# Will this change to a Trainium2 kernel pass its check?

The kernel runs 4 model parts in a row (falcon, t5enc, olmo, t5dec) on the 8 cores of one Trainium2 chip. It is written with Tile and Bass and kept as a source tree under src/, which a build step joins into one file. The check builds it, runs it in the instruction-level simulator with the race detector on, and compares the outputs with a reference. The source before the change passes.

## The change

~~~diff
--- a/src/falcon/down.py
+++ b/src/falcon/down.py
@@ -51,7 +51,7 @@
             relay.wait(k.nc.scalar, "pe", 1)
             relay.step("act", k.nc.scalar.copy(part[:], acc[:, :width]))
     deps = [*k.hid_ready[s], *k.ready_down[i]]
-    pe = k.op(f"{tag}.{i}.{lo}", {"pe": (mm_us(width, KF), k.scoped(tag, section))}, deps, 50 + s, opens=bank)
+    pe = k.others_done = k.op(f"{tag}.{i}.{lo}", {"pe": (mm_us(width, KF), k.scoped(tag, section))}, deps, 50 + s, opens=bank)
     copied = k.op(f"{tag}.{i}.{lo}.copy", {"act": (act_us(width), lambda: None)}, [pe], 9, closes=[pe])
     arrived = _to_distance(k, s, i, cut, part, copied)
     add = lambda: k.nc.vector.tensor_tensor(rest[:, cut], rest[:, cut], k.recv[s][:, i - 1, cut], ALU.add)
@@ -64,7 +64,7 @@
     def send():
         columns_to_all(k.ex, f"rows{s}", k.rows[s][:], k.final[s][:], group="rows")
         k.ex.arrive(f"rows{s}")
-    a = k.send(f"rows{s}", send, [ready], 5, 12.0)
+    a = k.rows_done[s] = k.send(f"rows{s}", send, [ready], 5, 12.0)
     _plan_store(k, s, slice(0, DC), a)
 def _plan_store(k, s, cut, arrived):
     pairs = []
--- a/src/falcon/stages.py
+++ b/src/falcon/stages.py
@@ -14,7 +14,7 @@
         super().__init__(prog, "falcon", plan(), BANKS)
 def up_to_hidden(k):
     k.w_up, k.ready_up, k.w_down, k.ready_down = {}, {}, {}, {}
-    k.hid, k.hid_ready, k.up_read = {}, {}, {}
+    k.hid, k.hid_ready, k.up_read, k.rows_done = {}, {}, {}, {}
     k.h_mid = k.tile("h_mid", [P, 8, KD // 4 * P], key="h", plus=8 * KB)
     k.h_in = k.tile("h_in", [P, 8, KD // 2 * P])
     k.mix_in = [k.tile(f"mix_in{s}", [P, 8, 2, P], key="mix_in", plus=s * 4 * KB) for s in range(NS)]
@@ -47,12 +47,13 @@
     plan_load_w_down(k, 0, k.up_read[3][1:2], 2.0)
     k.planner.run()
     k.ex.settle_all()
-def down_and_rows(k, guest):
+def down_and_rows(k, guest, first_x):
     k.rows = [k.tile(f"rows{s}", [P, 8, DC], key="rows", plus=s * 8 * KB) for s in range(NS)]
     k.final = [k.tile(f"final{s}", [P, DC], key="mix_src", plus=s * KB) for s in range(NS - 1)]
     k.final.append(k.rows[NS - 1][:, 0, :])
     k.recv = [k.tile(f"recv{s}", [P, 3, DC], key="recv", plus=s * 3 * KB) for s in range(NS)]
     k.ex.open(27, [*k.recv, *k.rows])
+    k.prog.next_x = NextX([k.rows[i // 2][:, block(i % 2, 4), :].rearrange("p r f -> p (r f)") for i in range(6)])
     guest(k, k.up_read[NS - 1][3])
     for s in range(NS):
         for lo, width, ready in plan_down(k, s):
@@ -60,7 +61,7 @@
                 plan_rows_to_all(k, s, ready)
             else:
                 plan_rows_to_rank0(k, s, lo, width, ready)
+    first_x(k, [k.others_done, k.rows_done[0]])
     k.planner.run()
     k.ex.settle_all()
-    k.prog.next_x = NextX([k.rows[i // 2][:, block(i % 2, 4), :].rearrange("p r f -> p (r f)") for i in range(6)])
 
--- a/src/schedule.py
+++ b/src/schedule.py
@@ -7,7 +7,7 @@
 LAYERS = {"falcon": falcon.Falcon, "t5enc": t5enc.Encoder, "olmo": olmo.Decoder, "t5dec": t5dec.CrossDecoder}
 STAGES = (
     ("falcon", falcon.up_to_hidden),
-    ("falcon", falcon.down_and_rows, ("t5enc", t5enc.plan_early)),
+    ("falcon", falcon.down_and_rows, ("t5enc", t5enc.plan_early), ("t5enc", t5enc.plan_first_x)),
     ("t5enc", t5enc.start),
     ("t5enc", t5enc.attention),
     ("t5enc", t5enc.hidden, ("olmo", olmo.load_half), ("t5dec", t5dec.load_source)),
@@ -20,6 +20,7 @@
     ("olmo", olmo.output_projection, ("t5dec", t5dec.fill)),
     ("t5dec", t5dec.early),
     ("olmo", olmo.hidden),
+    ("t5dec", t5dec.early_rest),
     ("olmo", olmo.down_and_rows, ("t5dec", t5dec.fill)),
     ("t5dec", t5dec.load_behind_x),
     ("t5dec", t5dec.self_attention, ("olmo", olmo.last_sums), ("olmo", olmo.last_rows)),
--- a/src/t5dec/stages.py
+++ b/src/t5dec/stages.py
@@ -36,8 +36,10 @@
     units(st, UNITS_OLMO[place])
 def early(st):
     st.stream.load(square(st, "wcv") + first_loads(st) + square(st, "wq"))
+def early_rest(st):
+    st.stream.load(square(st, "wk"))
 def load_behind_x(st):
-    st.stream.load(square(st, "wk") + square(st, "wv") + square(st, "wo"), gate=st.prog.next_x.rows)
+    st.stream.load(square(st, "wv") + square(st, "wo") + square(st, "wcq"), gate=st.prog.next_x.rows)
 def landing_zones(st):
     names = ("mix1_all", "u1_all", "u2_all")
     st.mix1_all, st.u1_all, st.u2_all = (st.tile(name, [P, KD, T]) for name in names)
@@ -83,8 +85,7 @@
     st.x1, sq1 = project_residual(st, "o", "wo", parts, x0, x0g, g_c, send_u1)
     units(st, UNITS_C[0])
     st.ex.exchange("q1", st.rows1[:], square_row(st, "o", sq1)[:], ROWS)
-    rest = square(st, "wcq") + ffn(st, 2) + ffn(st, 3) + w_down(st, DOWN_AHEAD)
-    st.stream.load(rest, gate=[st.u1_all[:], st.rows1[:]])
+    st.stream.load(ffn(st, 2) + ffn(st, 3) + w_down(st, DOWN_AHEAD), gate=[st.u1_all[:], st.rows1[:]])
     st.x1g = gained_residual(st, "x1g", st.x1, g_m)
     units(st, UNITS_C[1])
     st.ex.settle("shared")
--- a/src/t5enc/plan.py
+++ b/src/t5enc/plan.py
@@ -21,7 +21,7 @@
 PB = SN + N_SN * T * 4
 PT = PB + N_PB * T * 2
 BANKS = dict(pt=(0, 1), o=2, s=(4, 6))
-RINGS = dict(start=(4, 5, 2, 3, 0, 1, 6, 7), attention=(3,), hand_over=(4, 5, 6, 7, 3), ffn=range(8))
+RINGS = dict(start=(2, 3, 0, 1, 6, 7, 4, 5), attention=(3,), hand_over=(4, 5, 6, 7, 3), ffn=range(8))
 def plan():
     fixed = {name: at * KB for name, at in SBUF.items()}
     for i in range(6):
@@ -74,11 +74,10 @@
     t = lambda name, shape, dtype=BF16: e.tile(name, [P, *shape], dtype)
     e.v, e.ssqcol, e.colf = t("v", [NT, HEADS, DH + 1]), e.tiles("ssqcol", 2, [P, 32]), t("colf", [32], F32)
     e.ssq = [t(f"ssq_in{n}", [8 * 32 * len(group)]) for n, group in enumerate(SSQ_GROUPS)]
-    e.flip, e.g_af = t("flip", [P]), t("g_af", [KD], F32)
+    e.flip, e.g_af, e.xt = t("flip", [P]), t("g_af", [KD], F32), t("xt", [KD, T])
 def start_tiles(e):
     t = lambda name, shape, dtype=BF16: e.tile(name, [P, *shape], dtype)
-    e.x = e.prog.next_x.rows
-    e.xt, e.junk = (e.tile(name, shape) for name, shape in (("xt", [P, KD, T]), ("junk", [P, D])))
+    e.junk = t("junk", [D])
     e.qt, e.kt = (e.tile(name, [P, 2, T]) for name in ("qt", "kt"))
     e.rb, e.xres, e.xs = t("rb", [T], F32), t("xres", [2, T]), t("xs", [NT, CW])
     e.mixq, e.mixt = e.tiles("mixq", 2, [P, CW]), e.tiles("mixt", 2, [P, 2 * P])
--- a/src/t5enc/qkv.py
+++ b/src/t5enc/qkv.py
@@ -6,17 +6,21 @@
 def keep_busy(e, n):
     keep_warm(e.nc, n, e.next_bank()[:, :], e.const.zeros)
 def transpose_x(e, i):
-    nc = e.nc
+    views = [e.next_bank()[:].bitcast(BF16).rearrange("p (b t) -> p b t", t=P) for _ in range(2)]
+    turn_slots(e.nc, views, e.x[i], e.const.ident[:])
+    for evacuate in evacuations_x(e, i, lambda: views):
+        evacuate()
+def evacuations_x(e, i, views):
     acts = 4 if i < 2 else 2
-    views = [e.next_bank()[:].bitcast(BF16).rearrange("p (b t) -> p b t", t=P) for _ in range(2)]
-    turn_slots(nc, views, e.x[i], e.const.ident[:])
-    def scale(lo, hi):
-        gained(nc, e.xt[:, lo:hi, block(i)], views[lo // 8][:, lo % 8 : lo % 8 + hi - lo, :], e.g_a[:, lo:hi])
-    scale(0, 8)
-    for j in range(8, 8 + acts):
-        gain = e.g_af[:, j : j + 1]
-        nc.scalar.activation(out=e.xt[:, j, block(i)], in_=views[1][:, j - 8, :], func=ACTF.Copy, scale=gain)
-    scale(8 + acts, 16)
+    def act():
+        for j in range(8, 8 + acts):
+            gain = e.g_af[:, j : j + 1]
+            e.nc.scalar.activation(out=e.xt[:, j, block(i)], in_=views()[1][:, j - 8, :], func=ACTF.Copy, scale=gain)
+    def dve():
+        for lo, hi in ((0, 8), (8 + acts, 16)):
+            ps = views()[lo // 8][:, lo % 8 : lo % 8 + hi - lo, :]
+            gained(e.nc, e.xt[:, lo:hi, block(i)], ps, e.g_a[:, lo:hi])
+    return act, dve
 def row_stats(e, i):
     square_sums(e.nc, e.junk[:], e.x[i], e.ssx[:, i : i + 1])
     rstd_of(e, e.ssx[:, i : i + 1], e.rstd[:, i : i + 1], e.split[:, 2 * i : 2 * i + 2])
--- a/src/t5enc/stages.py
+++ b/src/t5enc/stages.py
@@ -1,9 +1,10 @@
-from src.common.config import CW, KD, P, block
+from src.common.config import BF16, CW, KD, P, block
 from src.common.constants import zero_one
 from src.common.exchange import BY_SENDER
 from src.common.handover import NextX, own_columns
 from src.common.order import run
-from src.common.planner import dve_us
+from src.common.pe import turn_slots
+from src.common.planner import Later, dve_us, mm_us
 from src.common.program import Layer
 from src.t5enc.attention import attend, normalize, scores, softmax, transpose_mix, transpose_p
 from src.t5enc.config import DH, NF, NT, N_HID, N_NEXT, N_SEND, T
@@ -12,7 +13,9 @@
 from src.t5enc.plan import (
     RINGS, attention_tiles, early_tiles, ffn_tiles, plan, plan_first_loads, rest_loads, start_tiles,
 )
-from src.t5enc.qkv import first_k, keep_busy, project_qk, project_v, row_broadcast, row_stats, scale_qk, transpose_x
+from src.t5enc.qkv import (
+    evacuations_x, first_k, keep_busy, project_qk, project_v, row_broadcast, row_stats, scale_qk, transpose_x,
+)
 class Encoder(Layer):
     def __init__(self, prog):
         super().__init__(prog, "t5enc", plan())
@@ -22,8 +25,18 @@
 def plan_early(e, host, after):
     early_tiles(e)
     loaded = plan_first_loads(e, host, after)
-    host.op("t5enc.constants", {"dve": (0.5 + dve_us(KD), lambda: constants(e))}, [loaded["g_a"]], prio=95)
+    e.has_gain = host.op("t5enc.constants", {"dve": (0.5 + dve_us(KD), lambda: constants(e))}, [loaded["g_a"]], prio=95)
     host.op("t5enc.late_constants", {"pool": (4.0, lambda: late_constants(e))}, [loaded["w_v"]], prio=95)
+def plan_first_x(e, host, after):
+    e.x = e.prog.next_x.rows
+    both = Later(lambda: host.tagged("st", (P, KD, P), BF16, name="first_x"))
+    def turn():
+        t = both.open()
+        turn_slots(e.nc, [t[:, block(n, 8), :] for n in range(2)], e.x[0], e.const.ident[:])
+    pe = host.op("t5enc.T0", {"pe": (mm_us(P, KD), turn)}, [*after, e.has_gain], prio=52, opens="st")
+    act, dve = evacuations_x(e, 0, lambda: [both[:, block(n, 8), :] for n in range(2)])
+    a = host.op("t5enc.T0.act", {"act": (1.2, act)}, [pe], prio=52)
+    host.op("t5enc.T0.dve", {"dve": (1.7, dve)}, [pe, a], prio=52, closes=[pe])
 def constants(e):
     nc = e.nc
     for col in (*e.ssqcol, e.colf):
@@ -88,12 +101,12 @@
         "V": lambda b: project_v(e, b)(),
     }
 START = """
-    T0 U0 T1 U1 B1 K0 T2 R0 K1 E0 R1 U2 E1 T3 K2 R2 E2 U3 T4 K3 R3 U4 E3 T5 K4 R4 K5 E4 U5
+    U0 T1 U1 B1 K0 T2 R0 K1 E0 R1 U2 E1 T3 K2 R2 E2 U3 T4 K3 R3 U4 E3 T5 K4 R4 K5 E4 U5
     R5 E5 Q0 V0
 """
 ATTENTION = """
     S0 Q2 S1 Q1 P0 V5 S2 V1 P1 V4 S3 V3 P2 S4 V2 P3 S5 A0 Q3 A1 N0 P4 M0 A2 P5 S6 Q4 S7 A3 N1
-    Q5 P6 M1 S8 A4 Y0 P7 A5 S9 N2 O0 P8 A6 X0 S10 H1 A7 M2 N3 P9 S11 O1
+    Q5 P6 M1 S8 A4 Y0 P7 A5 S9 N2 P8 A6 O0 X0 S10 H1 A7 M2 N3 P9 S11 O1
 """
 HAND_OVER = """
     A8 M3 A9 N4 P10 Y3 P11 X1 M4 A10 A11 F0.0 N5 O2 O3 M5
~~~

## Review

The diff moves xt from start_tiles to early_tiles in src/t5enc/plan.py and writes it during falcon.down_and_rows. Where is xt placed, and how does RINGS use the memory?

~~~text
$ cat -n src/t5enc/plan.py | sed -n '1,80p'
1	from concourse import bass
2	from src.common.arena import X_AT, Plan
3	from src.common.config import BF16, CW, D, F32, KB, KD, P, block
4	from src.common.stream import Load, by_blocks, by_rows
5	from src.t5enc.config import (
6	    DH, FC, HEADS, NB, NF, NT, N_HID, N_NEXT, N_PB, N_PT, N_SEND, N_SN, N_XY, SSQ_GROUPS, STRIP, T,
7	)
8	SBUF = dict(
9	    w_g=0,
10	    strips=20,
11	    w_u=56,
12	    w_o=76, qt=84, kt=87,
13	    w_k=92, w_q=100, w_v=108,
14	    xt=116,
15	    w_d=164,
16	)
17	MIX = 92 * KB
18	HID = (116 * KB, 126 * KB, 92 * KB, 102 * KB)
19	XYRAW = 136 * KB
20	SN = X_AT["olmo"]
21	PB = SN + N_SN * T * 4
22	PT = PB + N_PB * T * 2
23	BANKS = dict(pt=(0, 1), o=2, s=(4, 6))
24	RINGS = dict(start=(4, 5, 2, 3, 0, 1, 6, 7), attention=(3,), hand_over=(4, 5, 6, 7, 3), ffn=range(8))
25	def plan():
26	    fixed = {name: at * KB for name, at in SBUF.items()}
27	    for i in range(6):
28	        fixed |= {f"xy{i}": X_AT["t5enc"] + 4 * KB * i, f"mix{i}": MIX + 4 * KB * i, f"rows{i}": SN + 4 * KB * i}
29	        fixed[f"hid_all{i}"] = HID[i % N_HID]
30	    fixed |= {f"sn{n}": SN + T * 4 * n for n in range(N_SN)}
31	    fixed |= {f"pb{n}": PB + T * 2 * n for n in range(N_PB)}
32	    fixed |= {f"pt{n}": PT + T * 2 * n for n in range(N_PT)}
33	    fixed |= {"junk": PT, "xyraw": XYRAW}
34	    at = 20 * KB
35	    for names, size in (
36	        (("gu0", "gu1", "gu2"), 4 * P), (("gl0", "gl1", "gl2"), 2 * P), (("rb2_0", "rb2_1"), 4 * P),
37	        (("hid0", "hid1", "hid2"), 10 * P), (("sst0", "sst1"), 512),
38	        ([f"outp{n}" for n in range(NT)], 2 * CW),
39	    ):
40	        for name in names:
41	            fixed[name], at = at, at + size
42	    fixed |= {"g_a": 204 * KB, "own": X_AT["olmo own"]}
43	    rest = [(204 * KB + 32, 204 * KB + 896), (184 * KB, 189 * KB), (90 * KB, 92 * KB)]
44	    return Plan(fixed, [(189 * KB, 204 * KB), *rest], BANKS)
45	def plan_first_loads(e, host, after):
46	    halves = e.filled_parts("w_k", 2, [P, 8, CW], lambda n: by_rows(e.ins["w_k"])[:, block(n, 8), :], "w_k")
47	    g_a = e.filled("g_a", [P, KD], e.ins["g_a"][:].rearrange("(p j) -> p j", p=P))
48	    w_q, w_v = (e.filled(name, [P, KD, CW], by_rows(e.ins[name])) for name in ("w_q", "w_v"))
49	    e.w_k, e.g_a, e.w_q, e.w_v = [one.tile for one in halves], g_a.tile, w_q.tile, w_v.tile
50	    order = dict(w_k0=(0.5, halves[0]), w_k1=(0.5, halves[1]), g_a=(0.01, g_a), w_q=(1.0, w_q), w_v=(1.0, w_v))
51	    return {
52	        name: host.load(f"t5enc.{name}", mbytes, [one], [after], prio=55) for name, (mbytes, one) in order.items()
53	    }
54	def weight(e, which, k, cols):
55	    return e.w_k[k // 8][:, k % 8, cols] if which == "w_k" else {"w_q": e.w_q, "w_v": e.w_v}[which][:, k, cols]
56	def rest_loads(e):
57	    ins = e.ins
58	    strip = lambda h: bass.AP(ins["pos_bias"], h * NB, [[1, P], [1, STRIP]])
59	    loads = e.filled_parts("strip", HEADS, [P, STRIP], strip, "strips")
60	    e.bias = [one.tile for one in loads]
61	    e.g_m = e.tile("g_m", [P, 2])
62	    with e.nc.allow_non_contiguous_dma(reason="256 gains, 2 per partition"):
63	        e.stream.load([*loads, Load(e.g_m, ins["g_m"][:].rearrange("(m p) -> p m", p=P))])
64	    rows = ins["w_o"][:, :].rearrange("(r p j) n -> p r j n", p=P, j=2)
65	    loads = [e.filled("w_o", [P, KD, CW], rows, lambda t: t[:].rearrange("p (r j) n -> p r j n", j=2))]
66	    halves = lambda key, k, n, name: e.filled_parts(
67	        key, 2, [P, k, n], lambda half: by_blocks(ins[name][block(half, k * P), :]), key
68	    )
69	    w_g, w_u, w_d = halves("w_g", 8, FC, "w_gate"), halves("w_u", 8, FC, "w_up"), halves("w_d", 4 * NF, CW, "w_down")
70	    e.stream.load([*loads, w_g[0], w_u[0], w_g[1], w_u[1], *w_d])
71	    e.w_o = loads[0].tile
72	    e.w_g, e.w_u, e.w_d = ([one.tile for one in w] for w in (w_g, w_u, w_d))
73	def early_tiles(e):
74	    t = lambda name, shape, dtype=BF16: e.tile(name, [P, *shape], dtype)
75	    e.v, e.ssqcol, e.colf = t("v", [NT, HEADS, DH + 1]), e.tiles("ssqcol", 2, [P, 32]), t("colf", [32], F32)
76	    e.ssq = [t(f"ssq_in{n}", [8 * 32 * len(group)]) for n, group in enumerate(SSQ_GROUPS)]
77	    e.flip, e.g_af = t("flip", [P]), t("g_af", [KD], F32)
78	def start_tiles(e):
79	    t = lambda name, shape, dtype=BF16: e.tile(name, [P, *shape], dtype)
80	    e.x = e.prog.next_x.rows
~~~

src/t5enc/plan.py line 14 puts xt at 116 KB; its own layer's w_k, w_q, w_v lie from 92 KB, and RINGS holds bank lists. Which falcon tiles, by src/falcon/plan.py, lie over 116 KB and beyond, and which PSUM banks does falcon's tag st own?

~~~text
$ cat -n src/falcon/plan.py | sed -n '1,60p'
1	from src.common.arena import X_AT, Plan
2	from src.common.config import KB
3	SBUF = dict(
4	    w_up0=0, w_up1=16,
5	    x_late=0,
6	    h_in=16,
7	    w_o=32, mix_in=48,
8	    h2=64,
9	    x2=80,
10	    mix_src=88,
11	    x=92, xn=100, h=108, w_qkv=124, v=148, ka=153, qa=161, pt=169, mix=181, junk=182,
12	    w_up2=92, w_up3=108,
13	    w_down1=124, w_down2=140, recv=156, part=168, rest=181,
14	)
15	BANKS = dict(acc=(0, 1), s0=(2,), s1=(3,), st=(4,), pv=(6, 7))
16	def plan():
17	    fixed = {name: at * KB for name, at in SBUF.items()}
18	    return Plan({**fixed, "rows": X_AT["t5enc"]}, [(189 * KB, 204 * KB)])
~~~

The diff edits src/falcon/down.py around lines 51 to 67. Which op is the last to assign k.others_done, and what does it read?

~~~text
$ cat -n src/falcon/down.py | sed -n '1,80p'
1	from src.common.config import ALU, F32, KB, P
2	from src.common.handover import columns_to_all, store_rows, to_rank0
3	from src.common.pe import accumulate
4	from src.common.planner import Later, act_us, dve_us, mm_us
5	from src.common.routes import ALL_ENGINES, NEAR_ENGINES, lanes_to_rank0, to_distance
6	from src.falcon.config import DC, KF, NS
7	def _down_order(s):
8	    if s < NS - 1:
9	        return [(i, 0, DC) for i in (1, 2, 3, 0)]
10	    others = lambda lo, n: [(i, lo, n) for i in (1, 2, 3)]
11	    own = [(0, lo, P) for lo in range(0, DC, P)]
12	    return [*others(0, 256), own[0], *others(256, 128), *others(384, 128), *own[1:]]
13	def plan_down(k, s):
14	    rest = k.tile(f"rest{s}", [P, DC], F32, key="rest", plus=s * 2 * KB)
15	    sum_base = lambda: k.nc.vector.tensor_tensor(rest[:], k.x2[s][:], k.b_down[:], ALU.add)
16	    base = k.op(f"down{s}.base", {"dve": (0.6, k.scoped(f"down{s}", sum_base))}, [k.hid_ready[s][0]], 50 + s)
17	    got, done = {c: base for c in range(0, DC, P)}, []
18	    for n, (i, lo, width) in enumerate(_down_order(s)):
19	        bank, cut, columns = ("acc", "s0", "acc", "s1")[n % 4], slice(lo, lo + width), range(lo, lo + width, P)
20	        if s == NS - 1 and not i:
21	            bank = "pv" if lo < 2 * P else "acc"
22	        so_far = {got[c] for c in columns}
23	        if i:
24	            got.update(dict.fromkeys(columns, _plan_other(k, s, i, cut, bank, rest, so_far)))
25	        else:
26	            done.append((lo, width, _plan_own(k, s, cut, bank, rest, so_far)))
27	    return done
28	def _matmuls(k, s, i, cut, acc, f0, count):
29	    pairs = ((k.hid[s][:, f, :], k.w_down[i][f // 4][:, f % 4, cut]) for f in range(f0, f0 + count))
30	    return accumulate(k.nc, acc.opened()[:, : cut.stop - cut.start], pairs, start=f0 == 0, stop=f0 + count == KF)
31	def _plan_own(k, s, cut, bank, rest, so_far):
32	    name, width = f"down{s}.0.{cut.start}", cut.stop - cut.start
33	    acc = Later(lambda: k.tagged(bank, (P, DC), name="down"))
34	    steps = []
35	    for f0 in range(0, KF, 4):
36	        needs = [k.hid_ready[s][f0 // 4], k.ready_down[0][f0 // 4]]
37	        steps.append((f0, mm_us(width, 4), lambda f0=f0: _matmuls(k, s, 0, cut, acc, f0, 4), needs))
38	    first, prev = k.chain(name, f"down{s}", bank, steps, 50 + s)
39	    final = lambda: k.nc.vector.tensor_tensor(k.final[s][:, cut], acc[:, :width], rest[:, cut], ALU.add)
40	    cost = 0.1 + dve_us(width)
41	    return k.op(f"{name}.final", {"dve": (cost, k.scoped(f"down{s}", final))}, [prev, *so_far], 5, closes=[first])
42	def _plan_other(k, s, i, cut, bank, rest, so_far):
43	    tag, lo, width = f"down{s}", cut.start, cut.stop - cut.start
44	    acc = Later(lambda: k.tagged(bank, (P, DC), name="down"))
45	    part = k.tile(f"part{s}_{i}_{lo}", [P, width], key="part", plus=((3 * s + i - 1) * DC + lo) * 2)
46	    def section():
47	        acc.open()
48	        done = {("act", 1): [part, acc[:]], ("pe", 1): [k.hid[s], *k.w_down[i]]}
49	        with k.relay.section(f"{tag}_{i}", done) as relay:
50	            relay.step("pe", _matmuls(k, s, i, cut, acc, 0, KF))
51	            relay.wait(k.nc.scalar, "pe", 1)
52	            relay.step("act", k.nc.scalar.copy(part[:], acc[:, :width]))
53	    deps = [*k.hid_ready[s], *k.ready_down[i]]
54	    pe = k.op(f"{tag}.{i}.{lo}", {"pe": (mm_us(width, KF), k.scoped(tag, section))}, deps, 50 + s, opens=bank)
55	    copied = k.op(f"{tag}.{i}.{lo}.copy", {"act": (act_us(width), lambda: None)}, [pe], 9, closes=[pe])
56	    arrived = _to_distance(k, s, i, cut, part, copied)
57	    add = lambda: k.nc.vector.tensor_tensor(rest[:, cut], rest[:, cut], k.recv[s][:, i - 1, cut], ALU.add)
58	    return k.op(f"{tag}.{i}.{lo}.add", {"dve": (dve_us(width), k.scoped(tag, add))}, [arrived, *so_far], 50 + s)
59	def _to_distance(k, s, i, cut, part, copied):
60	    name, engines = f"part{s}_{i}_{cut.start}", ALL_ENGINES if i == 1 else NEAR_ENGINES
61	    dst = k.recv[s][:, i - 1, cut]
62	    return k.exchange(name, to_distance(name, engines, i, part[:], dst), "down", [dst], [copied], 8, 3.0)
63	def plan_rows_to_all(k, s, ready):
64	    def send():
65	        columns_to_all(k.ex, f"rows{s}", k.rows[s][:], k.final[s][:], group="rows")
66	        k.ex.arrive(f"rows{s}")
67	    a = k.send(f"rows{s}", send, [ready], 5, 12.0)
68	    _plan_store(k, s, slice(0, DC), a)
69	def _plan_store(k, s, cut, arrived):
70	    pairs = []
71	    for g in range(2):
72	        dst = k.prog.outs[0][(2 * s + g) * P : (2 * s + g + 1) * P, :].rearrange("p (c n) -> p c n", n=DC)
73	        pairs.append((dst[:, :, cut], k.rows[s][:, 4 * g : 4 * g + 4, cut]))
74	    emit = k.scoped(f"store{s}", lambda: store_rows(k.tc, pairs))
75	    k.op(f"store{s}.{cut.start}", {"sp": (0.5, emit)}, [arrived], 60)
76	def plan_rows_to_rank0(k, s, lo, width, ready):
77	    name, cut = f"rows{s}.{lo}", slice(lo, lo + width)
78	    piece = (k.rows[s][:, 0, cut], lambda rank: k.rows[s][:, rank, cut])
79	    lanes = lanes_to_rank0(small=width <= P)
80	    send = lambda: to_rank0(k.ex, {name: range(1, 8)}, [piece], own=False, lanes=lanes, group="rows")
~~~

The diff edits src/falcon/stages.py to build NextX earlier and to add first_x. Where do the rows tiles and NextX get made, relative to planner.run?

~~~text
$ cat -n src/falcon/stages.py | sed -n '1,67p'
1	from src.common.config import F32, KB, KD, P, block
2	from src.common.handover import NextX
3	from src.common.planner import Planned
4	from src.falcon.attention import plan_attention, plan_exchange_mix
5	from src.falcon.config import DC, NB, NS
6	from src.falcon.down import plan_down, plan_rows_to_all, plan_rows_to_rank0
7	from src.falcon.mlp import plan_load_w_down, plan_load_w_up, plan_up
8	from src.falcon.oproj import plan_ln2, plan_loads_o, plan_o_proj
9	from src.falcon.plan import BANKS, plan
10	from src.falcon.qkv import plan_ln1_qkv
11	from src.falcon.start import plan_constants, plan_zero_scores
12	class Falcon(Planned):
13	    def __init__(self, prog):
14	        super().__init__(prog, "falcon", plan(), BANKS)
15	def up_to_hidden(k):
16	    k.w_up, k.ready_up, k.w_down, k.ready_down = {}, {}, {}, {}
17	    k.hid, k.hid_ready, k.up_read = {}, {}, {}
18	    k.h_mid = k.tile("h_mid", [P, 8, KD // 4 * P], key="h", plus=8 * KB)
19	    k.h_in = k.tile("h_in", [P, 8, KD // 2 * P])
20	    k.mix_in = [k.tile(f"mix_in{s}", [P, 8, 2, P], key="mix_in", plus=s * 4 * KB) for s in range(NS)]
21	    k.h2 = [k.tile(f"h2_{s}", [P, 4, 4, P], key="h2", plus=s * 4 * KB) for s in range(NS)]
22	    k.st2 = [k.tile(f"st2_{s}", [P, 4, 6], F32) for s in range(NS)]
23	    k.ex.open(18, [k.h_mid, k.h_in, *k.mix_in, *k.h2, *k.st2])
24	    plan_constants(k)
25	    plan_zero_scores(k)
26	    plan_ln1_qkv(k)
27	    plan_loads_o(k)
28	    k.junk = [(k.tile(f"junk{n}", [P, 512], key="junk", plus=n * KB), None) for n in range(2)]
29	    mix_src = [k.tile(f"mix_src{s}", [P, 2, 2, P], key="mix_src", plus=s * KB) for s in range(NS)]
30	    mixed = [plan_attention(k, j, mix_src[j // 2]) for j in range(NB)]
31	    sent = [plan_exchange_mix(k, s, mix_src[s], mixed[2 * s : 2 * s + 2]) for s in range(NS)]
32	    stats = [plan_o_proj(k, s, sent[s]) for s in range(NS)]
33	    k.h2_in = [plan_ln2(k, s, stats[s]) for s in range(NS)]
34	    qkv = lambda b: [k.k_done[b], k.q_done[b], k.v_done[b], k.v_done[b + 1]]
35	    plan_load_w_up(k, 0, k.x_read, 1.3, pace=k.k_done[4])
36	    plan_load_w_up(k, 2, [*k.x2_ready, k.x_done[1]], 1.4, pace=k.k_done[4])
37	    plan_load_w_up(k, 3, qkv(0) + qkv(2), 1.5, pace=k.k_done[4])
38	    plan_load_w_up(k, 1, qkv(4) + qkv(6), 1.6)
39	    for s in range(NS):
40	        after = [k.last_exp]
41	        if s:
42	            after.append(k.settle(f"settle_h2_{s - 1}", "h2", k.h2_in[s - 1], 8.0, 8.5))
43	        plan_up(k, s, [k.h2_in[s], k.o_done[2]], after)
44	    plan_load_w_down(k, 1, qkv(6), 1.7, pace=k.hid_ready[1][1])
45	    plan_load_w_down(k, 2, mixed, 1.8)
46	    plan_load_w_down(k, 3, k.up_read[3][0:1], 1.9)
47	    plan_load_w_down(k, 0, k.up_read[3][1:2], 2.0)
48	    k.planner.run()
49	    k.ex.settle_all()
50	def down_and_rows(k, guest):
51	    k.rows = [k.tile(f"rows{s}", [P, 8, DC], key="rows", plus=s * 8 * KB) for s in range(NS)]
52	    k.final = [k.tile(f"final{s}", [P, DC], key="mix_src", plus=s * KB) for s in range(NS - 1)]
53	    k.final.append(k.rows[NS - 1][:, 0, :])
54	    k.recv = [k.tile(f"recv{s}", [P, 3, DC], key="recv", plus=s * 3 * KB) for s in range(NS)]
55	    k.ex.open(27, [*k.recv, *k.rows])
56	    guest(k, k.up_read[NS - 1][3])
57	    for s in range(NS):
58	        for lo, width, ready in plan_down(k, s):
59	            if s < NS - 1:
60	                plan_rows_to_all(k, s, ready)
61	            else:
62	                plan_rows_to_rank0(k, s, lo, width, ready)
63	    k.planner.run()
64	    k.ex.settle_all()
65	    k.prog.next_x = NextX([k.rows[i // 2][:, block(i % 2, 4), :].rearrange("p r f -> p (r f)") for i in range(6)])
~~~

Falcon has w_up3 at 108 KB and w_down1 at 124 KB, so t5enc's xt from 116 KB covers read weights; down.py line 54 gives the w_down reads on PE. Where are w_down and w_up placed per index?

~~~text
$ grep -rnE 'w_down|w_up[^a-z]|^T =|^T,|T = |^KF|^NS|KD =|X_AT|NextX|next_x|"st"|x_late' src
src/common/handover.py:5:class NextX:
src/common/config.py:9:KD = D // P
src/common/arena.py:5:CONST_AT = 209_792
src/common/arena.py:6:X_AT = {"t5enc": 32 * KB, "olmo": 140 * KB, "olmo own": 31 * KB, "t5dec": 128 * KB}
src/common/program.py:15:        self.next_x = None
src/t5dec/stages.py:15:from src.t5dec.plan import UNIT_BANKS, ffn, first_loads, mem, plan, square, w_down
src/t5dec/stages.py:40:    st.stream.load(square(st, "wk") + square(st, "wv") + square(st, "wo"), gate=st.prog.next_x.rows)
src/t5dec/stages.py:54:    [st.x] = st.prog.next_x.rows
src/t5dec/stages.py:86:    rest = square(st, "wcq") + ffn(st, 2) + ffn(st, 3) + w_down(st, DOWN_AHEAD)
src/t5dec/stages.py:101:    st.stream.load(w_down(st, DOWN_BEHIND), after=st.copied, desc=SMALL)
src/t5dec/cross.py:50:    pT = st.tile(f"cs_pT{2 * a + par}", [P, 8, P])
src/t5dec/config.py:2:T = 128
src/t5dec/config.py:8:KF = FF // P
src/t5dec/config.py:9:RT = S // P
src/t5dec/config.py:18:        "w_gate": cols, "w_up": cols, "w_down": cols, "mem": ("hbm", None), "g_c": (ALL8,), "g_m": (ALL8,),
src/t5dec/project.py:14:    xT = st.tile(f"{name}_x", [P, 2, T], F32)
src/t5dec/plan.py:38:    return [st.filled(f"{name}{n}", [P, 4, FL], slots(src)) for name, src in (("wg", "w_gate"), ("wu", "w_up"))]
src/t5dec/plan.py:39:def w_down(st, parts):
src/t5dec/plan.py:40:    src = by_rows(st.ins["w_down"])
src/t5dec/memory.py:11:    memT = st.tile(f"memT{n}", [P, KD, P])
src/t5dec/selfatt.py:26:    hT = st.tile("hT", [P, KD, T])
src/t5dec/selfatt.py:61:    qT, kT = st.t["qsT"], st.t["ksT"]
src/t5dec/selfatt.py:99:    pT = st.tile("ss_pT", [P, HL, T])
src/olmo/stages.py:27:    s.stream.load([half_load(s, 4), half_load(s, 5)], desc=SMALL, gate=[s.prog.next_x.behind])
src/olmo/stages.py:36:    s.x, s.xown = s.prog.next_x.rows, s.prog.next_x.own
src/olmo/stages.py:38:    s.xT = s.tile("xT", [P, KD, T])
src/olmo/stages.py:40:    s.qT, s.kT = s.tile("qT", [P, H, T]), s.tile("kT", [P, H, T])
src/olmo/stages.py:121:    s.x2T = s.tile("x2T", [P, KD, T])
src/olmo/config.py:2:T = 256
src/olmo/config.py:3:NT = T // P
src/olmo/config.py:7:FT = F // P
src/olmo/config.py:17:        "w_gate": cols, "w_up": cols, "w_down": (ALL8, None),
src/olmo/final.py:2:from src.common.handover import NextX, store_rows, to_rank0, tokens_to_all
src/olmo/final.py:29:    s.prog.next_x = NextX([x[:]])
src/olmo/plan.py:1:from src.common.arena import X_AT, Plan
src/olmo/plan.py:26:    fixed["mix_all0"] = X_AT["t5dec"]
src/olmo/plan.py:49:    views = [s.ins[m].rearrange("(r p i) n -> p r i n", p=P, i=2) for m in ("w_gate", "w_up")]
src/olmo/plan.py:54:    s.down_loads = s.filled_parts("wd", FT, [P, D], lambda k: s.ins["w_down"][block(k), :])
src/olmo/ffn.py:20:    s.hT = [s.tile(f"hT{m}", [P, T], key="hT", plus=512 * m) for m in range(FT)]
src/olmo/qkv.py:44:    ps = s.bank("st", [4, P])
(95 lines in all)
~~~

Line 3 of src/falcon/stages.py imports Planned from src/common/planner.py, which places ops by priority and banks. Does it keep equal-priority PE ops in listed order?

~~~text
$ cat -n src/common/planner.py | sed -n '1,80p'
1	from src.common.config import F32
2	from src.common.order import behind
3	from src.common.program import Layer
4	def mm_us(n, count=1):
5	    return count * max(n / 1950.0 + 0.0005, 0.026)
6	def act_us(n, scaled=False):
7	    return (0.27 if scaled else 0.18) + n / 1200.0
8	def dve_us(n, rate=1):
9	    return 0.07 + n / (960.0 * rate)
10	def load_us(mbytes):
11	    return mbytes / 0.29
12	SEM_US = 0.12
13	class Op:
14	    __slots__ = ("name", "ways", "deps", "prio", "opens", "closes", "lag", "end", "seq", "engine", "last", "pace")
15	    def __init__(self, name, ways, deps, prio, opens, closes, lag, seq, pace):
16	        self.name, self.ways, self.prio, self.lag = name, ways, prio, lag
17	        self.opens = (opens,) if isinstance(opens, str) else opens or ()
18	        self.closes = [c if isinstance(c, tuple) else (c, c.opens[0]) for c in closes]
19	        self.deps = [d for d in (*deps, pace) if d is not None]
20	        self.seq, self.end, self.engine, self.last, self.pace = seq, None, None, None, pace
21	class Planner:
22	    def __init__(self, banks, pace):
23	        self.ops, self.clock, self.draw = [], {}, pace
24	        self.slots = {tag: [0.0] * n for tag, n in banks.items()}
25	        self.turn = {tag: 0 for tag in banks}
26	    def op(self, name, ways, deps=(), prio=0, opens=None, closes=(), lag=SEM_US, pace=None):
27	        one = Op(name, ways, deps, prio, opens, list(closes), lag, len(self.ops), pace)
28	        self.ops.append(one)
29	        return one
30	    def _start(self, o, eng):
31	        ready = 0.0
32	        for d in o.deps:
33	            ready = max(ready, d.end + (d.lag if d.engine != eng else 0.0))
34	        for tag in o.opens:
35	            slot = self.slots[tag][self.turn[tag]]
36	            if slot is None:
37	                return None
38	            ready = max(ready, slot)
39	        return max(ready, self.clock.get(eng, 0.0))
40	    def _pick(self, avail):
41	        first, able = {}, {}
42	        for o in avail:
43	            found = [(s + cost, s, eng) for eng, (cost, _) in o.ways.items() if (s := self._start(o, eng)) is not None]
44	            if found:
45	                _, start, eng = min(found)
46	                able.setdefault(eng, []).append((start, o))
47	                first[eng] = min(first.get(eng, start), start)
48	        assert able, "planner: every available op waits for a PSUM bank, such as " + avail[0].name
49	        eng = min(first, key=first.get)
50	        start, o = min(
51	            ((start, o) for start, o in able[eng] if start <= first[eng] + 0.02), key=lambda so: (so[1].prio, so[1].seq)
52	        )
53	        return o, eng, start
54	    def run(self):
55	        waits, users, avail, held = {}, {}, [], {}
56	        for o in self.ops:
57	            pending = [d for d in o.deps if d.end is None]
58	            for d in pending:
59	                users.setdefault(d, []).append(o)
60	            if pending:
61	                waits[o] = len(pending)
62	            else:
63	                avail.append(o)
64	        self.ops = []
65	        while avail:
66	            o, eng, start = self._pick(avail)
67	            avail.remove(o)
68	            for tag in o.opens:
69	                turn = self.turn[tag]
70	                held[o, tag], self.slots[tag][turn] = turn, None
71	                self.turn[tag] = (turn + 1) % len(self.slots[tag])
72	            cost, emit = o.ways[eng]
73	            o.engine, o.end = eng, start + cost
74	            self.clock[eng] = o.end
75	            o.last = emit()
76	            if o.pace:
77	                self.draw(o.last, o.pace.last)
78	            for opener, tag in o.closes:
79	                assert (opener, tag) in held, f"planner: {o.name} closes {opener.name}, which holds no bank"
80	                self.slots[tag][held.pop((opener, tag))] = o.end + SEM_US
~~~

The same file continues beyond line 80 with more of the planner that src/falcon/down.py calls. How do Planned methods handle bank slots?

~~~text
$ cat -n src/common/planner.py | sed -n '81,160p'
81	            for u in users.get(o, ()):
82	                waits[u] -= 1
83	                if not waits[u]:
84	                    del waits[u]
85	                    avail.append(u)
86	        assert not waits, "planner: unreachable ops, such as " + next(iter(waits)).name
87	class Later:
88	    def __init__(self, make):
89	        self.make, self.tile = make, None
90	    def open(self):
91	        self.tile = self.make()
92	        return self.tile
93	    def opened(self):
94	        return self.open() if self.tile is None else self.tile
95	    def __getitem__(self, key):
96	        return self.tile[key]
97	class Planned(Layer):
98	    def __init__(self, prog, name, plan, tags):
99	        super().__init__(prog, name, plan)
100	        pace = lambda later, earlier: behind(self.tc, later, earlier, "pacing")
101	        self.planner = Planner({tag: len(order) for tag, order in tags.items()}, pace)
102	        self.planner.clock["sp"] = 0.9
103	        self.op = self.planner.op
104	        self.turns = {tag: self.banks(order) for tag, order in tags.items()}
105	    def tagged(self, tag, shape, dtype=F32, name=None):
106	        return self.turns[tag].next(list(shape), dtype, name or tag)
107	    def scoped(self, scope, emit):
108	        def run():
109	            with self.nc.named_scope(scope):
110	                return emit()
111	        return run
112	    def chain(self, name, scope, tag, steps, prio, after=None):
113	        first = prev = None
114	        for step, us, emit, deps in steps:
115	            ways, opens = {"pe": (us, self.scoped(scope, emit))}, None if first else tag
116	            prev = self.op(f"{name}.{step}", ways, [prev or after, *deps], prio, opens=opens)
117	            first = first or prev
118	        return first, prev
119	    def load(self, name, mbytes, loads, deps=(), prio=0, pace=None, lag=2.3, parts=False):
120	        emit = lambda: (self.stream.load_parts if parts else self.stream.load)(loads)
121	        return self.op(name, {"sp": (load_us(mbytes), emit)}, deps, prio, lag=lag, pace=pace)
122	    def send(self, name, emit, deps, prio, lag):
123	        return self.op(name, {"pool": (0.5, self.scoped(name, emit))}, deps, prio, lag=lag)
124	    def exchange(self, name, plan, group, zones, deps, prio, lag):
125	        def emit():
126	            self.ex.send(plan, group)
127	            self.ex.arrive(name, zones)
128	        return self.send(name, emit, deps, prio, lag)
129	    def settle(self, name, group, sent, us, prio):
130	        a = self.op(name + ".wait", {name: (us, lambda: None)}, [sent], lag=0.0)
131	        return self.op(name, {"pool": (0.1, self.scoped(name, lambda: self.ex.settle(group)))}, [a], prio)
~~~

src/falcon/down.py lines 54 and 10-12 with planner.py lines 50-52 show sequence order breaks ties, so the slice's i=1 ops have lower seq than the last. The grep was cut off at 40 lines and left the w_down placement, T and handover unanswered. Which tile names and offsets do the down and up weights take in src/falcon/mlp.py, from the import in stages.py line 7?

~~~text
$ cat -n src/falcon/mlp.py | sed -n '1,60p'
1	from concourse import bass
2	from src.common.config import ACTF, KB, KD, P, block
3	from src.common.pe import project_T
4	from src.common.planner import Later, mm_us
5	from src.common.routes import xor_index
6	from src.common.stream import by_blocks
7	from src.falcon.config import DC, KF
8	from src.falcon.start import column
9	def _plan_parts(k, key, shape, src, name, deps, prio, pace):
10	    loads = k.filled_parts(f"{name}_", 4, shape, lambda part: lambda: by_blocks(src(part)), key)
11	    ops = [k.load(f"{name}.{part}", 0.5, [one], deps, prio=prio, pace=pace) for part, one in enumerate(loads)]
12	    return [one.tile for one in loads], ops
13	def plan_load_w_up(k, q, deps, prio, pace=None):
14	    def rows(i):
15	        row = xor_index(k.prog.pid(k.nc.sync) % 4, i) * DC
16	        return k.ins["w_up"][bass.ds(row, DC), q * 512 : (q + 1) * 512]
17	    k.w_up[q], k.ready_up[q] = _plan_parts(k, f"w_up{q}", [P, 4, 512], rows, f"w_up{q}", deps, prio, pace)
18	def plan_load_w_down(k, i, deps, prio, pace=None):
19	    def columns(part):
20	        column = xor_index(k.prog.pid(k.nc.sync) % 4, i) * DC
21	        return k.ins["w_down"][part * 4 * P : (part + 1) * 4 * P, bass.ds(column, DC)]
22	    key = ("w_up1", "w_down1", "w_down2", "w_up0")[i]
23	    k.w_down[i], k.ready_down[i] = _plan_parts(k, key, [P, 4, DC], columns, f"w_down{i}", deps, prio, pace)
24	def plan_up(k, s, arrived, after):
25	    nc, tag = k.nc, f"up{s}"
26	    over = {} if s == 0 else dict(key="h2", plus=(s - 1) * 4 * KB)
27	    hid = k.tile(f"hid{s}", [P, KF, P], **over)
28	    k.hid[s], k.hid_ready[s], k.up_read[s] = hid, [], []
29	    for q in range(4):
30	        acc, steps = Later(lambda: k.tagged("acc", (P, 4, P), name="up")), []
31	        for f in range(4):
32	            def pe(q=q, f=f, acc=acc):
33	                weight = lambda d, f: k.w_up[q][d // 4][:, d % 4, block(f)]
34	                project_T(nc, lambda f: acc.opened()[:, f, :], weight, lambda d: k.h2[s][:, d // 4, d % 4, :], [f])
35	            steps.append((f"{q}.{f}", mm_us(P, KD), pe, [*arrived, *k.ready_up[q]]))
36	        first, prev = k.chain(tag, tag, "acc", steps, 40 + s)
37	        k.up_read[s].append(prev)
38	        def act(q=q, acc=acc):
39	            for f in range(4):
40	                last = nc.scalar.activation(
41	                    hid[:, 4 * q + f, :], acc[:, f, :], ACTF.Gelu_apprx_tanh, bias=column(k, "b_up", 4 * q + f)
42	                )
43	            return last
44	        deps = [prev, k.ready_vec["b_up"], *after]
45	        k.hid_ready[s].append(k.op(f"{tag}.{q}.gelu", {"act": (1.1, k.scoped(tag, act))}, deps, 6, closes=[first]))
~~~

mlp.py line 22 puts w_down[1] at 124 to 140 KB, under xt, and w_down[0] at 16 KB; the priced PE order reads 124 to 140 KB before T0. The diff also loads t5dec's wk before olmo's down stage and wcq behind x: at which bytes do t5dec's squares lie?

~~~text
$ cat -n src/t5dec/plan.py | sed -n '1,60p'
1	from src.common.arena import Plan
2	from src.common.config import CW, D, KB, KD, P
3	from src.common.stream import by_rows, one_row
4	from src.t5dec.config import FL, RT
5	SBUF = {
6	    **{f"{name}{n}": 76 + 4 * n for n in range(4) for name in ("mem", "memT")},
7	    **{f"memT{n}": 4 * n - 16 for n in range(4, RT)},
8	    "wck": 56, "wcv": 64, "kT": 72, "v": 176,
9	    "wq": 152, "wv": 160, "wk": 168, "wo": 195, "wcq": 180, "g_a_row": 16, "g_c_row": 203, "g_m_row": 203.5,
10	    "x_squares": 52, "mix1_all": 136, "u1_all": 140, "u2_all": 144, "mix2_all": 188, "outg": 176, "hid_all": 56,
11	    "wco": 92, "wg0": 100, "wu0": 105, "wg1": 110, "wu1": 115,
12	    "wg2": 160, "wu2": 165, "wg3": 170, "wu3": 152,
13	    **{f"wd{n}": at for n, at in enumerate((20, 22.5, 25, 27.5, 120, 157, 0, 2.5))},
14	    **{f"cs_p{n}": 76 + 2 * n for n in range(4)}, **{f"cs_pT{n}": 84 + 2 * n for n in range(4)},
15	    **{f"{name}{n}": 180 + 0.5 * (3 * n + i) for n in range(5) for i, name in enumerate(("gs", "gl", "us"))},
16	}
17	BANKS = dict(
18	    g_a=5, hT=(4, 5), qsT=2, rsb1=5, ksT=3, ss=(2, 3), vs=2, ss_r=4, ss_p=5, ss_m=4,
19	    v=0, xs=5, g_c=5, g_m=4, o=(2, 3), o_row=4,
20	    qc=(2, 3), rs2=1, cs=((4, 6), (2, 4)), cs_p=((1, 6), (1, 2)), cs_m=(7, 3), cs_x=(0, 6), co=(2, 4), co_row=5,
21	    x2n=(0, 1), ff=(2, 4, 5, 6, 7), ff_up=3, rs3=0, rsb3=1, down=(0, 1),
22	)
23	UNIT_BANKS = (0, 1)
24	def plan():
25	    fixed = {name: int(at * KB) for name, at in SBUF.items()}
26	    small = [(124, 128), (148, 152), (192, 195), (204, 204.875), (30, 52)]
27	    return Plan(fixed, [(int(lo * KB), int(hi * KB)) for lo, hi in small], BANKS)
28	def square(st, name):
29	    return [st.filled(name, [P, KD, CW], by_rows(st.ins[name[0] + "_" + name[1:]]))]
30	def row(st, name, width):
31	    return [st.filled(f"{name}_row", [1, width], one_row(st.ins[name]))]
32	def mem(st, n):
33	    return [st.filled(f"mem{n}", [P, D], st.ins["mem"][P * n : P * n + P, :])]
34	def first_loads(st):
35	    return row(st, "g_a", D) + row(st, "g_c", CW) + row(st, "g_m", CW)
36	def ffn(st, n):
37	    slots = lambda src: by_rows(st.ins[src])[:, 4 * n : 4 * n + 4, :]
38	    return [st.filled(f"{name}{n}", [P, 4, FL], slots(src)) for name, src in (("wg", "w_gate"), ("wu", "w_up"))]
39	def w_down(st, parts):
40	    src = by_rows(st.ins["w_down"])
41	    return [st.filled(f"wd{n}", [P, 5, CW], src[:, 5 * n : 5 * n + 5, :]) for n in parts]
~~~

t5dec's src/t5dec/plan.py line 9 puts wk at 168, wcq at 180 KB, each KD rows of CW; line 8 names v at 176. Line 2 of src/olmo/final.py and the diff point to olmo's tail. Which olmo tiles lie over 168 to 176 and 180 to 188 KB while hidden and down run?

~~~text
$ cat -n src/olmo/plan.py | sed -n '1,62p'
1	from src.common.arena import X_AT, Plan
2	from src.common.config import CW, D, KB, KD, P, block
3	from src.common.stream import Load, one_row
4	from src.olmo.config import E, F, FT
5	SBUF = dict(
6	    xT=0,
7	    w_q0=32, w_q1=36, w_k0=40, w_k1=44, w_v0=48, w_v1=52, comb=112, ang4=113,
8	    prob0=32, prob1=33, qh0=35, kh0=35.5, qh1=36, kh1=36.5, wo=168,
9	    x2T=32, hT=40, part=44, yn0=44, yn1=48,
10	    wg0=92, wu0=96, wg1=100, wu1=104, wg2=108, wu2=112, wg3=116, wu3=120, wg4=124,
11	    wu4=148, wg5=152, wu5=156, wg6=160, wu6=164, wg7=168, wu7=172,
12	    **{f"wd{k}": 92 + 4 * k for k in range(8)},
13	    mix_all1=132, part_all0=136,
14	    late=140,
15	)
16	LANDING = dict(y_all0=4160, y_all1=4160, y_own0=544, y_own1=544, ssq_all=512, part_all1=4 * KB)
17	BANKS = dict(
18	    xt=(4, 5, 6, 7), q=(0, 2), k=(1, 3), v=(4, 5), ang=3, gb=(1, 2), gm=7, st=6,
19	    tot=6, keys=(0, 4), queries=(1, 7), sc=((2, 3), (6, 0)), pt=((4, 1), (4, 5)), mx=((2, 3), (6, 7)),
20	    x2=((0, 1, 2, 3), (6, 7, 4, 5)), y=((4, 5), (6, 7)), gu=range(8),
21	    dn=(((0,), (1,), (2,), (3,)), ((5,), (6,), (7, 2), (5, 3))),
22	    oss=(6, 0), ft=(0, 6), fo=(4, 7),
23	)
24	def plan():
25	    fixed, at = {name: int(at * KB) for name, at in SBUF.items()}, 180 * KB
26	    fixed["mix_all0"] = X_AT["t5dec"]
27	    for name, size in LANDING.items():
28	        fixed[name], at = at, at + size
29	    return Plan(fixed, [(8 * KB, 20 * KB), (at, 204 * KB + 896), (20 * KB, 31 * KB)], BANKS)
30	def half_load(s, n):
31	    m, h = ("w_q", "w_k", "w_v")[n // 2], n % 2
32	    one = s.filled(f"{m}{h}", [P, 8, CW], s.ins[m].rearrange("(h p k) n -> h p k n", p=P, k=8)[h])
33	    s.w |= {(m, 8 * h + k): one.tile[:, k, :] for k in range(8)}
34	    return one
35	def first_loads(s):
36	    ins = s.ins
37	    s.grow, s.gm8, s.ang4 = s.tile("grow", [1, 3, CW]), s.tile("gm8", [8, CW]), s.tile("ang4", [64, 2, 4, 64])
38	    loads = [Load(s.grow, one_row(ins[m]), s.grow[:, j, :]) for j, m in enumerate(("g_qn", "g_kn", "g_a2"))]
39	    loads.append(Load(s.gm8, ins["g_m2"].rearrange("(b c) -> b c", b=8)))
40	    angles = lambda m: ins[m].rearrange("(a b) e -> a b e", b=4)
41	    loads += [Load(s.ang4, angles(m), s.ang4[:, j, :, :]) for j, m in enumerate(("cos", "sin"))]
42	    s.stream.load(loads)
43	def wo_load(s):
44	    one = s.filled("wo", [P, KD, CW], s.ins["w_o"].rearrange("(h e) n -> e h n", e=E))
45	    s.wo = one.tile
46	    return one
47	def ffn_tiles(s):
48	    s.wgu, s.gu_loads = {}, []
49	    views = [s.ins[m].rearrange("(r p i) n -> p r i n", p=P, i=2) for m in ("w_gate", "w_up")]
50	    for r in range(KD // 2):
51	        for j in range(2):
52	            s.gu_loads.append(s.filled(f"w{'gu'[j]}{r}", [P, 2, F], views[j][:, r, :, :]))
53	            s.wgu[j, r] = s.gu_loads[-1].tile
54	    s.down_loads = s.filled_parts("wd", FT, [P, D], lambda k: s.ins["w_down"][block(k), :])
55	    s.wd = [one.tile for one in s.down_loads]
~~~

src/olmo/plan.py lines 10-16 and 25-28 place wg7 and wu7 at 168 to 176 KB under wk, and y_all0, y_all1 (4,160 bytes each from 180 KB) under the moved wcq. In src/olmo/final.py, named in the grep, when do y_all0 and y_all1 last get read?

~~~text
$ cat -n src/olmo/final.py | sed -n '1,75p'
1	from src.common.config import ALU, CW, D, F32, P, block
2	from src.common.handover import NextX, store_rows, to_rank0, tokens_to_all
3	from src.common.norms import inv_root_act, square_sums
4	from src.common.pe import accumulate
5	from src.olmo.config import EPS, TOK
6	def fold(s, i):
7	    ps = s.bank("fo", [P, CW], n=i)
8	    rows = lambda b: s.part_all[i][b // 2][:, block(b % 2, CW)]
9	    accumulate(s.nc, ps[:], ((s.fold[:, 8 - b : 8 - b + P], rows(b)) for b in range(8)))
10	    return ps[:]
11	def square_rows(s, y, i):
12	    st = s.fs[i] = s.tile(f"fs{i}", [P, 2], F32)
13	    square_sums(s.nc, s.tile("junk", [P, CW])[:], y, st[:, 0:1])
14	    s.nc.vector.tensor_tensor(out=s.late[:, 2 + i, :], in0=y, in1=s.gm[:], op=ALU.mult)
15	def norm_and_add(s, i, out):
16	    st, t = s.fs[i], s.late[:, 2 + i, :]
17	    total = s.bank("ft", [P, 1], n=i)
18	    accumulate(s.nc, total[:], [(s.blk[:], st[:, 0:1])])
19	    inv_root_act(s.nc, st[:, 1:2], total[:], 1.0 / D, EPS)
20	    s.nc.vector.scalar_tensor_tensor(
21	        out=out, in0=t, scalar=st[:, 1:2], in1=s.late[:, i, :], op0=ALU.mult, op1=ALU.add
22	    )
23	def rows_to_all(s, src):
24	    x = s.tile("x_next", [P, D], key="mix_all0")
25	    s.ex.land(x)
26	    tokens_to_all(s.ex, "x_next", x[:], src)
27	    s.ex.arrive("x_next")
28	    store_rows(s.tc, [(s.prog.outs[2][0:P, :], x[:])])
29	    s.prog.next_x = NextX([x[:]])
30	def rows_to_rank0(s, slots):
31	    def stores(ranks):
32	        at = P + ranks[0] * TOK
33	        out = s.prog.outs[2][at : at + len(ranks) * TOK, :].rearrange("(r t) (b c) -> (t b) r c", t=TOK, b=8)
34	        return [(out, slots[:, ranks[0] : ranks[-1] + 1, :])]
35	    sets = {None: range(0, 1), "rows_near": range(1, 4), "rows_far": range(4, 8)}
36	    to_rank0(s.ex, sets, [(slots[:, 0, :], lambda rank: slots[:, rank, :])], own=False, stores=stores)
~~~

final.py did not show the readers of y_all0 and y_all1; it has x_next and part_all. The diff also moves O0 between A6 and A7, and src/t5enc/plan.py line 23 gives o bank 2, line 24 attention ring bank 3. Which bank do O and A open, and who lands in and reads y_all?

~~~text
$ grep -rnE 'bank\("o"|next_bank\(|y_all|"O": |"A": |"N": |rows_to_rank0\(s|def (attend|normalize|output_proj)' src
src/t5dec/stages.py:131:    rows_to_rank0(st, res)
src/t5dec/stages.py:132:def rows_to_rank0(st, res):
src/t5dec/memory.py:59:        "A": lambda _: gains(st, "g_a", [P, KD], "o (p k) -> o k p"),
src/olmo/stages.py:49:    s.y_all = [s.tile(f"y_all{i}", [P, N_CORES, YW], F32) for i in range(NT)]
src/olmo/stages.py:55:    s.ex.land(s.ssq_all, *s.mix_all, *s.y_all, *s.y_own, *s.part_all[0], *s.part_all[1])
src/olmo/stages.py:129:def output_projection(s, fill):
src/olmo/stages.py:135:        s.ex.exchange(f"y{i}", s.y_all[i][:], s.ys[i][:], BY_SENDER, group="sends")
src/olmo/stages.py:136:    s.stream.load(s.gu_loads[2:], gate=[s.y_all[1][:]])
src/olmo/stages.py:201:    rows_to_rank0(s, s.slots)
src/olmo/final.py:30:def rows_to_rank0(s, slots):
src/olmo/plan.py:16:LANDING = dict(y_all0=4160, y_all1=4160, y_own0=544, y_own1=544, ssq_all=512, part_all1=4 * KB)
src/olmo/attention.py:39:def normalize(s, i, h):
src/olmo/oproj.py:28:    ya = s.y_all[i]
src/falcon/ln1.py:92:    def normalize(self, b, ways, after=None):
src/falcon/ln1.py:96:    def normalize_share(self, tag, n, into, prio, after, lag):
src/t5enc/stages.py:20:    def next_bank(self):
src/t5enc/stages.py:68:    e.pt_bank, e.o_bank = [e.bank("pt", [P, 512], n=n) for n in range(2)], e.bank("o", [P, 512])
src/t5enc/stages.py:73:            first.extend(e.next_bank() for _ in range(2))
src/t5enc/stages.py:128:        "A": lambda u: attend(e, u),
src/t5enc/stages.py:129:        "N": lambda i: normalize(e, i),
src/t5enc/stages.py:135:        "O": output,
src/t5enc/attention.py:29:def attend(e, u):
src/t5enc/attention.py:33:def normalize(e, i):
src/t5enc/attention.py:38:    view = e.next_bank()[:].bitcast(BF16)[:, 0 : 2 * P]
src/t5enc/ffn.py:21:    bank = e.next_bank()
src/t5enc/ffn.py:30:    banks = [e.next_bank() for _ in range(NF)]
src/t5enc/ffn.py:57:    nc, bank, hid = e.nc, e.next_bank(), e.hid_all[i]
src/t5enc/qkv.py:7:    keep_warm(e.nc, n, e.next_bank()[:, :], e.const.zeros)
src/t5enc/qkv.py:11:    views = [e.next_bank()[:].bitcast(BF16).rearrange("p (b t) -> p b t", t=P) for _ in range(2)]
src/t5enc/qkv.py:34:    bank = e.next_bank()
src/t5enc/qkv.py:38:    bank, x = e.next_bank(), lambda k: e.xt[:, k, block(i)]
src/t5enc/qkv.py:60:    bank = e.next_bank()
src/t5enc/oproj.py:8:    view = e.next_bank()[:].bitcast(BF16)
src/t5enc/oproj.py:17:    bank, mixed = e.next_bank(), lambda k: e.mix[i][:, k // 2, block(k % 2)]
src/t5enc/oproj.py:31:    sq, bank = e.sq[i % N_XY], e.next_bank()
~~~

src/t5enc/oproj.py takes next_bank, while src/t5enc/stages.py line 68 allots o_bank by the name o; src/olmo/oproj.py line 28 reads y_all, which src/olmo/stages.py line 135 exchanges. The size behind tag st, the guard of rows0's arrival and the place of olmo's s.slots were not shown and stay open. Does the changed kernel pass the check?

## Verdict

1. The change runs T0 inside falcon's down stage, builds NextX before the planner runs, loads wk and wcq earlier, and moves O0.
2. xt starts at 116 KB. falcon's w_up3 (108 KB) and w_down[1] (124 to 140 KB, mlp.py line 22) lie there. Before, xt was made after the stage. Now T0 depends on others_done, the PE op (3, 384) of the last slice. The i=1 ops have lower seq and the same priority; (1, 384) takes s1, which the previous slice's own sum likely frees in time, so it comes first. recv begins at 156 KB, outside the range if xt takes 24 KB.
3. rows0 is read by T0 after rows_done[0], in emission order. The wait on the remote arrival was not read; it is likely made by ex.arrive.
4. Tag st names bank 4, and the tile likely needs banks 4 and 5; no other falcon tag names 5. Its size was not read. The start ring now uses 4 and 5 last.
5. O0 between A6 and A7: oproj.py takes next_bank, in attention bank 3, while o_bank is bank 2. The two share no bank.
6. wk (168 KB) covers wg7 and wu7; early_rest comes after olmo.hidden. wcq (180 KB) lies over y_all0 and part of y_all1, exchanged in output_projection, and its load is gated on x. The place of s.slots is open.
7. The risk that weighs most is item 2, and it comes out ordered.

Forecast: passes.

## The check

~~~text
tile_stack_falcon_t5_olmo_t5dec.py: 50 modules, 3278 lines
Relative error of output 0 in the simulator: 4.741e-03
Relative error of output 1 in the simulator: 6.352e-03
Relative error of output 2 in the simulator: 7.200e-03
Relative error of output 3 in the simulator: 8.164e-03
1 passed
~~~

## What the pass rests on

The check passed, with output 0 at 4.741e-03. The dependency of t5enc.T0 on k.others_done is the candidate order, since xt overlaps w_down[1]. How does src/common/arena.py, which src/t5enc/plan.py line 2 imports, create tiles whose bytes overlap?

~~~text
$ cat -n src/common/arena.py | sed -n '1,80p'
1	from concourse import mybir
2	from src.common.config import BF16, F32, KB, P
3	SBUF_BYTES = 212_480
4	BANK, BANKS = 2048, 8
5	CONST_AT = 209_792
6	X_AT = {"t5enc": 32 * KB, "olmo": 140 * KB, "olmo own": 31 * KB, "t5dec": 128 * KB}
7	def size_of(shape, dtype):
8	    size = mybir.dt.size(dtype)
9	    for n in shape[1:]:
10	        size *= n
11	    return -(-size // 32) * 32
12	class Plan:
13	    def __init__(self, fixed, small, banks=()):
14	        self.fixed, self.free, self.placed = fixed, [list(stretch) for stretch in small], {}
15	        self.banks = dict(banks)
16	        self.asked = set()
17	    def check(self):
18	        entries = {*self.fixed, *(("bank", name) for name in self.banks)}
19	        assert self.asked >= entries, entries - self.asked
20	    def leave(self, n):
21	        self.free[n][0] = self.free[n][1]
22	    def place(self, key, size):
23	        self.asked.add(key)
24	        if key in self.fixed:
25	            return self.fixed[key]
26	        if key not in self.placed:
27	            stretch = next((s for s in self.free if s[0] + size <= s[1]), None)
28	            assert stretch, f"no {size} bytes left for {key}: {self.free}"
29	            self.placed[key] = stretch[0]
30	            stretch[0] += size
31	        return self.placed[key]
32	class Banks:
33	    def __init__(self, arena, order):
34	        self.arena, self.order, self.turn = arena, list(order), 0
35	    def next(self, shape, dtype=F32, name="turn"):
36	        index = self.order[self.turn % len(self.order)]
37	        self.turn += 1
38	        return self.arena.bank(f"{name}_b{index}", index, shape, dtype)
39	class Arena:
40	    def __init__(self, sbuf, psum):
41	        self.sbuf, self.psum = sbuf, psum
42	    def tile(self, plan, name, shape, dtype=BF16, key=None, plus=0, bufs=1):
43	        size = size_of(shape, dtype)
44	        at = plan.place(key or name, size * bufs) + plus
45	        assert shape[0] <= P and at + size * bufs <= SBUF_BYTES, (name, at, size)
46	        return self.sbuf.tile(list(shape), dtype, name=name, offset=at, bufs=bufs)
47	    def bank(self, name, index, shape, dtype=F32):
48	        assert index * BANK + size_of(shape, dtype) <= BANKS * BANK, (name, index)
49	        return self.psum.tile(list(shape), dtype, name=name, offset=BANK * index)
~~~

The tile method of Layer comes from src/common/program.py, named in planner.py line 3. Does it claim bytes when a tile is made?

~~~text
$ cat -n src/common/program.py | sed -n '1,80p'
1	from contextlib import contextmanager
2	from src.common.arena import Arena, Banks, size_of
3	from src.common.config import BF16, F32, P
4	from src.common.constants import Constants
5	from src.common.exchange import Exchange
6	from src.common.order import Relay
7	from src.common.pe import keep_warm
8	from src.common.stream import Load, Stream
9	class Program:
10	    def __init__(self, tc, ins, outs, sbuf, psum):
11	        self.tc, self.nc, self.ins, self.outs = tc, tc.nc, ins, outs
12	        self.arena = Arena(sbuf, psum)
13	        self.stream, self.exchange, self.relay = Stream(tc), Exchange(tc), Relay(tc)
14	        self.const = Constants(tc.nc, self.arena)
15	        self.next_x = None
16	        self._pids = {}
17	    def pid(self, engine):
18	        if engine.engine not in self._pids:
19	            self._pids[engine.engine] = engine.partition_id()
20	        return self._pids[engine.engine]
21	@contextmanager
22	def program(tc, ins, outs):
23	    with (
24	        tc.sbuf_pool(name="arena", bufs=1) as sbuf,
25	        tc.psum_pool(name="banks", bufs=1) as psum,
26	        tc.manual_schedule(),
27	    ):
28	        prog = Program(tc, ins, outs, sbuf, psum)
29	        yield prog
30	        prog.exchange.close()
31	class Layer:
32	    def __init__(self, prog, name, plan):
33	        self.prog, self.name, self.plan = prog, name, plan
34	        self.tc, self.nc, self.const = prog.tc, prog.nc, prog.const
35	        self.stream, self.ex, self.relay = prog.stream, prog.exchange, prog.relay
36	        self.ins = {k[len(name) + 1 :]: v for k, v in prog.ins.items() if k.startswith(name + "_")}
37	        self.t = {}
38	    def tile(self, name, shape, dtype=BF16, **how):
39	        self.t[name] = self.prog.arena.tile(self.plan, name, shape, dtype, **how)
40	        return self.t[name]
41	    def tiles(self, name, count, shape, dtype=BF16, **how):
42	        return [self.tile(f"{name}{n}", shape, dtype, **how) for n in range(count)]
43	    def filled(self, name, shape, src, out=None, **how):
44	        tile = self.tile(name, shape, **how)
45	        return Load(tile, src, out and out(tile))
46	    def filled_parts(self, name, count, shape, src, key=None):
47	        place = lambda n: {} if key is None else dict(key=key, plus=n * size_of(shape, BF16))
48	        return [self.filled(f"{name}{n}", shape, src(n), **place(n)) for n in range(count)]
49	    def bank(self, name, shape, dtype=F32, n=()):
50	        index = self.plan.banks[name]
51	        self.plan.asked.add(("bank", name))
52	        for one in (n,) if isinstance(n, int) else n:
53	            index = index[one]
54	        return self.prog.arena.bank(f"{name}_b{index}", index, shape, dtype)
55	    def banks(self, order):
56	        return Banks(self.prog.arena, order)
57	    def keep_warm(self, n, bank):
58	        ps = self.prog.arena.bank(f"warm_b{bank}", bank, [P, 512])
59	        keep_warm(self.nc, n, ps[:], self.const.zeros)
~~~

arena.py line 46 gives xt a fixed offset and program.py line 38 claims nothing more when a tile is made, so those lines show no holding back of an xt write for w_down[1] reads emitted later. How do outputs or reads fail once T0 no longer follows k.others_done?

k.others_done makes T0, and so its xt evacuations, follow the last slice's matmuls on w_down[1], at 124 to 140 KB under xt. Without it T0 needs rows_done[0] and has_gain. Its priority 52 beats 53 of the last slice, and rows0 likely arrives by the planner's clock while slice 2 runs. The evacuations should then be emitted ahead of the last slice's i=1 matmuls, which read xt's bytes as weights.

~~~diff
--- a/src/falcon/stages.py
+++ b/src/falcon/stages.py
@@ -61,7 +61,7 @@
                 plan_rows_to_all(k, s, ready)
             else:
                 plan_rows_to_rank0(k, s, lo, width, ready)
-    first_x(k, [k.others_done, k.rows_done[0]])
+    first_x(k, [k.rows_done[0]])
     k.planner.run()
     k.ex.settle_all()
 
~~~

The run should fail with a bad read: a PE matmul of down3 with i=1 likely reads a w_down1 weight tile, and the message should call the bytes potentially conflicting with xt.

~~~text
tile_stack_falcon_t5_olmo_t5dec.py: 50 modules, 3278 lines
E   concourse.bass_interp.DeadlockException: Deadlock detected!
E   Tile xt_6809 (needed by I-9693, InstActivation from src/t5enc/qkv.py:18) is waiting for a slot of tag 'offset=118784 bytes=24576 bufs=1 align_bytes=32' of pool 'arena' (bufs=1); live tiles on the bytes of that tag's free slots: w_down1_0_260, w_down1_1_261, w_down1_2_262, w_down1_3_263.
E   If tiles on the same bytes must be live at the same time, give one of them other bytes, for example with offset= or a larger ring window.
Core 0 deadlocked waiting for tile slot xt_6809 (space=SB, bytes=3145728, tag=Some("offset=118784 bytes=24576 bufs=1 align_bytes=32_arena_95")) in I-9693
(cores stuck: [0]; every core's waits and its program are in check.log)
1 failed
~~~

## Why

In src/falcon/stages.py, first_x receives k.others_done, last assigned in src/falcon/down.py to the PE op (3, 384), listed after the matmuls on w_down1. xt starts at 118,784, takes 24,576 bytes and overlaps the w_down1 tiles. With the dependency the check passed; with it alone removed, the build failed: xt, needed by the activation at src/t5enc/qkv.py:18, waited for a slot while w_down1_0 to w_down1_3 were live. The ring order and the t5dec loads were not varied.

The verdict was right. The try slipped in expecting a bad read: Tile's scheduler refused the order at the build, and the cores never ran.

In these runs, xt written after falcon's last matmuls on w_down1 held, and T0 freed from k.others_done left xt waiting on live w_down1 tiles.

Read before the verdict: src/t5enc/plan.py:1-80, src/falcon/plan.py:1-60, src/falcon/down.py:1-80, src/falcon/stages.py:1-67, src/common/planner.py:1-80, src/common/planner.py:81-160, src/falcon/mlp.py:1-60, src/t5dec/plan.py:1-60, src/olmo/plan.py:1-62, src/olmo/final.py:1-75.
